# Will this change to a Trainium2 kernel pass its check?

The kernel runs 3 model parts in a row (aimv2, helium, llama1b) on the 8 cores of one Trainium2 chip. It is written with Tile and Bass and kept as a source tree under src/, which a build step joins into one file. The check builds it, runs it in the instruction-level simulator with the race detector on, and compares the outputs with a reference. The source before the change passes.

## The change

~~~diff
--- a/src/llama1b/outputs.py
+++ /dev/null
@@ -1,22 +0,0 @@
-from src.common.types import P
-def rows(a, t):
-    return a.yN[t], lambda r: a.yN[t][:, r, :], a.yn[t][:]
-def block(b, t):
-    return b.yN[t], lambda r: b.yN[t][:, r, :], b.ys[t][:]
-def y0(k, a, t):
-    return k.outs[0][t * P : (t + 1) * P, :].rearrange("p (r c) -> p r c", c=P), a.yN[t][:]
-def y1(k, b, t):
-    return k.outs[1][t * P : (t + 1) * P, :], b.yN[t][:]
-def send_first(k, a, b):
-    k.exchange.collect([rows(a, 1), rows(a, 2), rows(a, 3), block(b, 0)])
-def store_first(k, a, b):
-    k.exchange.store([y0(k, a, 1), y0(k, a, 2), y0(k, a, 3), y1(k, b, 0)])
-def send_last(k, a, b):
-    k.exchange.collect([rows(a, 0), block(b, 1), block(b, 2)])
-def store_last(k, a, b):
-    k.exchange.store([y0(k, a, 0), y1(k, b, 1), y1(k, b, 2)])
-def store_y2(k, c):
-    k.nc.sync.dma_start(k.outs[2][:, :], c.yN[:])
-def send_nothing_more(k):
-    k.exchange.close()
-
--- a/src/llama1b/project.py
+++ b/src/llama1b/project.py
@@ -10,6 +10,4 @@
     k.act.wait(n)
     k.give(k.act.add(nc.scalar.copy(c.ys[:], out)), BANK)
     k.act.over(k.bank[BANK], c.ys)
-def send(k, c):
-    k.exchange.gather(c.yN[:], c.ys[:], "R b c -> S b R c")
 
--- /dev/null
+++ b/src/outputs.py
@@ -0,0 +1,20 @@
+from src.common.types import P
+def rows(a, t):
+    return a.yN[t], lambda r: a.yN[t][:, r, :], a.yn[t][:]
+def block(b, t):
+    return b.yN[t], lambda r: b.yN[t][:, r, :], b.ys[t][:]
+def y0(k, a, t):
+    return k.outs[0][t * P : (t + 1) * P, :].rearrange("p (r c) -> p r c", c=P), a.yN[t][:]
+def y1(k, b, t):
+    return k.outs[1][t * P : (t + 1) * P, :], b.yN[t][:]
+def send_first(k, a, b):
+    k.exchange.collect([rows(a, 1), rows(a, 2), rows(a, 3), block(b, 0)])
+def store_first(k, a, b):
+    k.exchange.store([y0(k, a, 1), y0(k, a, 2), y0(k, a, 3), y1(k, b, 0)])
+def send_last(k, a, b, c):
+    k.exchange.gather(c.yN[:], c.ys[:], "R b c -> S b R c")
+    k.exchange.collect([rows(a, 0), block(b, 1), block(b, 2)])
+    k.exchange.close()
+def store_last(k, a, b, c):
+    k.exchange.store([y0(k, a, 0), y1(k, b, 1), (k.outs[2][:, :], c.yN[:]), y1(k, b, 2)])
+
--- a/src/schedule.py
+++ b/src/schedule.py
@@ -1,4 +1,5 @@
 from contextlib import ExitStack
+from src import outputs
 from src.aimv2 import attention as a_att
 from src.aimv2 import fold as a_fold
 from src.aimv2 import loads as a_loads
@@ -23,7 +24,6 @@
 from src.llama1b import enter as l_enter
 from src.llama1b import loads as l_loads
 from src.llama1b import mix as l_mix
-from src.llama1b import outputs as l_outputs
 from src.llama1b import plan as l_plan
 from src.llama1b import project as l_project
 from src.llama1b import qkv as l_qkv
@@ -109,13 +109,13 @@
         (l_enter.gain, c), (l_loads.load_cache, c, "v", [c.xg]), (l_loads.load_back, c, [c.xg]), (l_qkv.products, c, 0), (l_enter.sums, c), (l_enter.roots, c),
         (weights, b, 1, 0), (weights, b, 1, 1), (l_qkv.products, c, 1), (l_qkv.tables, c), (l_qkv.rotate, c), *mix(1),
         *keys[2:], (a_fold.rows, a, 3),
-        (l_scores.spread, c), *front(2)[:4], (l_scores.scores, c), (l_outputs.send_first, a, b), (l_outputs.store_first, a, b),
+        (l_scores.spread, c), *front(2)[:4], (l_scores.scores, c), (outputs.send_first, a, b), (outputs.store_first, a, b),
         *front(2)[4:], (l_scores.weights, c), (down, a, t0), (a_down.send, a, t0),
         (h_norm.tables, b, 2), (h_qkv.swap, b, 2), (h_qkv.values, b, 2), (l_mix.turn, c), (h_qkv.rotate, b, 2), (h_project.own_columns, a, b, 2),
         (warm, 4, 2), (l_mix.values, c), (l_mix.lift, c), (l_mix.send, c),
         (scores, b, 2, 0), (scores, b, 2, 1), (warm, 4, 2), (weights, b, 2, 0), (weights, b, 2, 1), *mix(2),
         (h_project.run, b, 1), (a_fold.run, a, t0), (a_fold.rows, a, t0),
-        (l_project.run, b, c), (l_project.send, c), (warm, 2, 8), (h_project.run, b, 2), (l_outputs.send_last, a, b), (l_outputs.send_nothing_more,),
-        (l_outputs.store_y2, c), (l_outputs.store_last, a, b),
+        (l_project.run, b, c), (warm, 2, 8), (h_project.run, b, 2),
+        (outputs.send_last, a, b, c), (outputs.store_last, a, b, c),
     ]
 
~~~

## Review

The change moves the gather of c.yN behind the last projection and puts the y2 store inside one exchange.store. Where are exchange, gather, collect, close and store defined and called across src/?

~~~text
$ grep -rnE 'exchange|def (gather|collect|close|store)\b' src
src/aimv2/project.py:18:    k.exchange.gather(p.x1R[t][:], p.x1s[t][:], "R p c -> S p R c")
src/aimv2/fold.py:16:    k.exchange.gather(p.zR[t - 1][:], p.ys[t][:], "R p c -> S p R c")
src/aimv2/attention.py:51:    k.exchange.gather(p.mixR[t][:], p.mixs[t][:], "R p c -> S p R c")
src/aimv2/mlp_down.py:22:    k.exchange.scatter(p.dnR[t][:], p.dns[t][:], "R p S c -> S p R c")
src/schedule.py:11:from src.common import arena, consts, exchange, gains
src/schedule.py:40:        with exchange.opened(tc, a.received + b.received + c.received, 32) as k.exchange, tc.manual_schedule():
src/common/core.py:13:        self.exchange = None
src/common/exchange.py:21:    def gather(self, received, sent, pattern):
src/common/exchange.py:25:    def close(self):
src/common/exchange.py:31:    def collect(self, moves):
src/common/exchange.py:40:    def store(self, pairs):
src/llama1b/mix.py:50:    k.exchange.gather(c.mixR[:], c.mixs[:], "R p h b -> S p R h b")
src/llama1b/outputs.py:11:    k.exchange.collect([rows(a, 1), rows(a, 2), rows(a, 3), block(b, 0)])
src/llama1b/outputs.py:13:    k.exchange.store([y0(k, a, 1), y0(k, a, 2), y0(k, a, 3), y1(k, b, 0)])
src/llama1b/outputs.py:15:    k.exchange.collect([rows(a, 0), block(b, 1), block(b, 2)])
src/llama1b/outputs.py:17:    k.exchange.store([y0(k, a, 0), y1(k, b, 1), y1(k, b, 2)])
src/llama1b/outputs.py:21:    k.exchange.close()
src/llama1b/project.py:14:    k.exchange.gather(c.yN[:], c.ys[:], "R b c -> S b R c")
src/llama1b/enter.py:17:    k.exchange.gather(c.xR[:], c.xs[:], "R p j c -> S p R j c")
src/helium/attention.py:51:    k.exchange.gather(b.mixR[t][:], b.mixs[t][:], "R p h c -> S p R h c")
~~~

The grep shows the definitions in src/common/exchange.py, lines 21 to 40, and src/llama1b/project.py line 14 as the old y2 gather. What do gather, collect, close and store wait on, and which engine issues each?

~~~text
$ cat -n src/common/exchange.py | sed -n '1,70p'
1	from contextlib import contextmanager
2	from concourse import mybir
3	from concourse.libnrt import ArmIdentity
4	from concourse.replica_groups import get_dma_mask_from_physical
5	from src.common.types import CORES, EVERYONE
6	NODE = 128
7	class Exchange:
8	    def __init__(self, tc, handle):
9	        self.tc, self.cc = tc, handle
10	        self.free = list(handle.sems)
11	        self.sent, self.count, self.sources = self.free.pop(0), 0, []
12	        self.where = {arm.logical: arm.pa for arm in (ArmIdentity(i, n=NODE) for i in range(NODE))}
13	        masks = [get_dma_mask_from_physical(self.where[r].phys, self.where[0].phys) for r in range(CORES)]
14	        self.arrivals = sum(bin(mask).count("1") for mask in masks)
15	    def broadcast(self, received, sent, **pattern):
16	        sem = self.free.pop(0)
17	        inc = self.cc.remote_dma_broadcast_einops(received, sent, remote_sem=sem, local_sem=self.sent, **pattern)
18	        self.count += self.tc.nc.gpsimd.remote_dma_broadcast_local_sem_inc
19	        self.sources.append(sent)
20	        self.cc.wait_inc(sem, inc, acquire=[received])
21	    def gather(self, received, sent, pattern):
22	        self.broadcast(received, sent, repeat=pattern)
23	    def scatter(self, received, sent, pattern):
24	        self.broadcast(received, sent, rearrange=pattern)
25	    def close(self):
26	        self.cc.wait_inc(self.sent, self.count, acquire_for_writing=self.sources, block_collective=True)
27	    def arms(self, engine):
28	        for arm in self.tc.SwitchCoreId([engine], n=NODE):
29	            rank = arm.logical % CORES
30	            yield arm, rank, self.where[arm.logical - rank]
31	    def collect(self, moves):
32	        sems = [self.free.pop(0) for _ in moves]
33	        for arm, rank, root in self.arms(mybir.EngineType.Pool):
34	            mask = get_dma_mask_from_physical(arm.pa.phys, root.phys)
35	            for sem, (_, slot, sent) in zip(sems, moves):
36	                self.cc.remote_dma(slot(rank), sent, remote_sem=sem, pid=root.pnc, routing_id=root.rid, dma_engine_mask=mask)
37	            if rank == 0:
38	                for sem, (buffer, _, _) in zip(sems, moves):
39	                    self.cc.wait_inc(sem, self.arrivals, acquire=[buffer[:]])
40	    def store(self, pairs):
41	        for _, rank, _ in self.arms(mybir.EngineType.SP):
42	            if rank == 0:
43	                for dst, src in pairs:
44	                    self.tc.nc.sync.dma_start(dst, src)
45	@contextmanager
46	def opened(tc, buffers, count):
47	    with tc.collective(replica_groups=EVERYONE, shared_outs=[b[:] for b in buffers], sems=count) as handle:
48	        yield Exchange(tc, handle)
~~~

Lines 15 to 44 show that gather calls cc.wait_inc on its own remote semaphore and appends its source for close, and that store issues on nc.sync only under rank 0. The moved gather belongs to src/llama1b/project.py line 14, per the first grep. Which engine writes c.ys before the gather, and by what is that write ordered for a later reader?

~~~text
$ cat -n src/llama1b/project.py | sed -n '1,20p'
1	from src.common import matmul
2	from src.llama1b.config import KT, OUT, SEQS
3	BANK = 3
4	def run(k, b, c):
5	    nc, out = k.nc, k.bank[BANK][0:SEQS, 0:OUT]
6	    k.take(k.pe, BANK)
7	    matmul.accumulate(nc, out, [(c.mixR[:, i // 2, i % 2, :], c.wo[:, i, :]) for i in range(KT)], stop=False)
8	    n = k.pe.add(nc.tensor.matmul(out, k.consts.pick[:], b.ys[0][:], start=False, stop=True))
9	    k.pe.over(c.mixR, c.wo, b.ys[0])
10	    k.act.wait(n)
11	    k.give(k.act.add(nc.scalar.copy(c.ys[:], out)), BANK)
12	    k.act.over(k.bank[BANK], c.ys)
13	def send(k, c):
14	    k.exchange.gather(c.yN[:], c.ys[:], "R b c -> S b R c")
~~~

project.py lines 10 to 12 show nc.scalar copying PSUM bank 3 into c.ys and marking it through k.act.over. What does the list in src/schedule.py put between the copy and the moved gather?

~~~text
$ cat -n src/schedule.py | sed -n '80,122p'
80	        CUT, (gains.turn, 7, 2), CUT, (warm, 4, 3),
81	        (sq, a, t1, k.dve), (h_loads.load_front, b, 1, [a.sq[1]]), (h_loads.load_back, b, [a.sq[1]]),
82	        (u, a, t1, 0), (sums, a, t1), (roots, a, t1), (u, a, t1, 1), (act, a, t1), (o, a, t0), (o_send, a, t0),
83	        (sq, a, t2, k.dve), (u, a, t2, 0), (sums, a, t2), (roots, a, t2), (turn, a, t1), (warm, 2, 1),
84	        (down, a, t1), (a_down.send, a, t1), (u, a, t2, 1), (act, a, t2), (sq, a, t3, k.act), (h_weights.add_up, b, (0, 1)),
85	        (u, a, t3, 0), (sums, a, t3), (roots, a, t3), (turn, a, t2), (down, a, t2), (a_down.send, a, t2),
86	        (a_fold.run, a, t1), (a_fold.send, a, t1), (h_weights.add_up, b, range(2, 8)),
87	        (u, a, t3, 1), (sq, a, t0, k.act), (h_weights.angles, b), (act, a, t3), (u, a, t0, 0), (sums, a, t0), (roots, a, t0), (u, a, t0, 1),
88	    ]
89	def helium(k, a, b, c):
90	    u, act, turn, down, sq, sums, roots = a_up.products, a_up.activate, a_up.turn, a_down.run, a_up.squares, a_up.sums, a_up.roots
91	    t0, t3 = 0, 3
92	    def rotate(t):
93	        return [(h_norm.tables, b, t), (h_qkv.swap, b, t), (h_qkv.values, b, t), (h_qkv.rotate, b, t), (h_project.own_columns, a, b, t)]
94	    def mix(t):
95	        return [(h_att.mix, b, t, 0), (h_att.mix, b, t, 1), (h_att.send, b, t)]
96	    def front(t):
97	        return [(h_norm.squares, a, b, t), (h_qkv.products, a, b, t, 0), (h_norm.sums, b, t), (h_norm.roots, b, t),
98	                (h_qkv.products, a, b, t, 1), (h_qkv.rounded, b, t)]
99	    scores, weights = h_att.scores, h_att.weights
100	    keys = l_cache.steps(k, c)
101	    return [
102	        *front(0)[:1], (l_loads.load_cache, c, "k", [b.sq[0]]), (l_loads.load_front, c, [b.sq[0]]),
103	        *front(0)[1:], (a_fold.run, a, 2), (a_fold.send, a, 2), (act, a, t0), *rotate(0), (turn, a, t3), (warm, 2, 1),
104	        (scores, b, 0, 0), (scores, b, 0, 1), (warm, 2, 2), (weights, b, 0, 0), (warm, 2, 1), (weights, b, 0, 1), (turn, a, t0), (warm, 2, 2), *mix(0),
105	        (down, a, t3), (a_down.send, a, t3), *front(1), (warm, 2, 10),
106	        (h_project.run, b, 0), (l_enter.pick, b, c), (l_enter.send, c),
107	        (a_fold.run, a, t3), (a_fold.send, a, t3), *rotate(1), keys[0], (scores, b, 1, 0), (scores, b, 1, 1), keys[1],
108	        (a_fold.rows, a, 1), (a_fold.rows, a, 2),
109	        (l_enter.gain, c), (l_loads.load_cache, c, "v", [c.xg]), (l_loads.load_back, c, [c.xg]), (l_qkv.products, c, 0), (l_enter.sums, c), (l_enter.roots, c),
110	        (weights, b, 1, 0), (weights, b, 1, 1), (l_qkv.products, c, 1), (l_qkv.tables, c), (l_qkv.rotate, c), *mix(1),
111	        *keys[2:], (a_fold.rows, a, 3),
112	        (l_scores.spread, c), *front(2)[:4], (l_scores.scores, c), (l_outputs.send_first, a, b), (l_outputs.store_first, a, b),
113	        *front(2)[4:], (l_scores.weights, c), (down, a, t0), (a_down.send, a, t0),
114	        (h_norm.tables, b, 2), (h_qkv.swap, b, 2), (h_qkv.values, b, 2), (l_mix.turn, c), (h_qkv.rotate, b, 2), (h_project.own_columns, a, b, 2),
115	        (warm, 4, 2), (l_mix.values, c), (l_mix.lift, c), (l_mix.send, c),
116	        (scores, b, 2, 0), (scores, b, 2, 1), (warm, 4, 2), (weights, b, 2, 0), (weights, b, 2, 1), *mix(2),
117	        (h_project.run, b, 1), (a_fold.run, a, t0), (a_fold.rows, a, t0),
118	        (l_project.run, b, c), (l_project.send, c), (warm, 2, 8), (h_project.run, b, 2), (l_outputs.send_last, a, b), (l_outputs.send_nothing_more,),
119	        (l_outputs.store_y2, c), (l_outputs.store_last, a, b),
120	    ]
~~~

The change adds src/outputs.py directly below src and imports it with "from src import outputs". Which files exist in src/?

~~~text
$ wc -l src/*
    1 src/NAME
   51 src/aimv2/attention.py
   11 src/aimv2/config.py
   26 src/aimv2/fold.py
   27 src/aimv2/loads.py
   22 src/aimv2/mlp_down.py
   84 src/aimv2/mlp_up.py
   42 src/aimv2/norm.py
   65 src/aimv2/plan.py
   18 src/aimv2/project.py
   39 src/aimv2/qkv.py
  206 src/build.py
   39 src/common/arena.py
   53 src/common/consts.py
   28 src/common/core.py
   48 src/common/exchange.py
   24 src/common/gains.py
   45 src/common/lanes.py
   15 src/common/matmul.py
   14 src/common/norms.py
   24 src/common/places.py
   21 src/common/play.py
    9 src/common/softmax.py
   27 src/common/stream.py
   11 src/common/types.py
    7 src/common/warm.py
   51 src/helium/attention.py
   12 src/helium/config.py
   16 src/helium/loads.py
   43 src/helium/norm.py
   44 src/helium/plan.py
   20 src/helium/project.py
   54 src/helium/qkv.py
   17 src/helium/weights.py
   22 src/llama1b/cache.py
   12 src/llama1b/config.py
   37 src/llama1b/enter.py
   19 src/llama1b/loads.py
   50 src/llama1b/mix.py
   21 src/llama1b/outputs.py
   57 src/llama1b/plan.py
   14 src/llama1b/project.py
   41 src/llama1b/qkv.py
   57 src/llama1b/scores.py
   14 src/main.py
  120 src/schedule.py
 1678 total
~~~

The printed lines of schedule.py end at the send and store entries, and the file list shows src/common/play.py. How does play issue them, and does it sort the entries by engine or insert waits?

~~~text
$ cat -n src/common/play.py | sed -n '1,21p'
1	CUT = "cut"
2	OUTSIDE = ("send", "store", "load")
3	def play(k, name, steps):
4	    inside, count = [], 0
5	    def flush():
6	        nonlocal count
7	        if inside:
8	            with k.section(f"{name}{count}"):
9	                for fn, *args in inside:
10	                    fn(k, *args)
11	            inside.clear()
12	            count += 1
13	    for step in steps:
14	        if step == CUT:
15	            flush()
16	        elif step[0].__name__.split("__")[-1].startswith(OUTSIDE):
17	            flush()
18	            step[0](k, *step[1:])
19	        else:
20	            inside.append(step)
21	    flush()
~~~

Schedule line 118 places h_project.run for tile 2 ahead of the moved gather; its file is src/helium/project.py. Which PSUM bank and engines does that run use?

~~~text
$ cat -n src/helium/project.py | sed -n '1,20p'
1	from src.common import matmul
2	from src.common.types import P, ds
3	from src.helium.config import HEADS, OUT, OUT_KT
4	BANK = (2, 5, 4)
5	def own_columns(k, a, b, t):
6	    b.at["owned", t] = k.pool.add(k.nc.gpsimd.tensor_copy(b.zown[t][:], a.zR[t][:, ds(k.own_slot, 2), :]))
7	    k.pool.over(b.zown[t], a.zR[t])
8	def run(k, b, t):
9	    nc, number = k.nc, BANK[t]
10	    out = k.bank[number][:, 0:OUT]
11	    k.take(k.pe, number)
12	    k.pe.wait(b.at["owned", t])
13	    matmul.accumulate(nc, out, [(b.mixR[t][:, i // HEADS, i % HEADS, :], b.wo[:, i, :]) for i in range(OUT_KT)], stop=False)
14	    for j in range(2):
15	        inst = nc.tensor.matmul(out[:, j * P : (j + 1) * P], b.zown[t][:, j, :], k.consts.ident[:], start=False, stop=j == 1)
16	    n = k.pe.add(inst)
17	    k.pe.over(b.mixR[t], b.wo, b.zown[t])
18	    k.act.wait(n)
19	    b.at["projected", t] = k.give(k.act.add(nc.scalar.copy(b.ys[t][:], out)), number)
20	    k.act.over(k.bank[number], b.ys[t])
~~~

project.py line 12 of llama1b calls k.act.over with c.ys, and the lanes behind it are not yet shown. What do add, wait and over do in src/common/lanes.py, and does over release a tile or only mark it?

~~~text
$ cat -n src/common/lanes.py | sed -n '1,45p'
1	from contextlib import contextmanager
2	from dataclasses import dataclass
3	@dataclass(frozen=True)
4	class Mark:
5	    lane: "Lane"
6	    section: int
7	    n: int
8	class Lane:
9	    def __init__(self, tc, engine, name):
10	        self.engine, self.sem = engine, tc.alloc_semaphore(name)
11	        self.n, self.section, self.done = 0, 0, None
12	    def begin(self, section, done):
13	        self.n, self.section, self.done = 0, section, done
14	    def add(self, inst):
15	        inst.then_inc(self.sem, 1)
16	        self.n += 1
17	        return Mark(self, self.section, self.n)
18	    def wait(self, *marks):
19	        for m in marks:
20	            if m is not None and m.section == self.section:
21	                self.engine.wait_ge(m.lane.sem, m.n)
22	    def over(self, *tensors):
23	        self.done.setdefault((self.sem, self.n), []).extend(t[:] for t in tensors)
24	class Lanes:
25	    def __init__(self, tc):
26	        nc = tc.nc
27	        self.tc, self.sections = tc, 0
28	        self.touched = {}
29	        self.pe = Lane(tc, nc.tensor, "pe")
30	        self.act = Lane(tc, nc.scalar, "act")
31	        self.dve = Lane(tc, nc.vector, "dve")
32	        self.pool = Lane(tc, nc.gpsimd, "pool")
33	        self.all = (self.pe, self.act, self.dve, self.pool)
34	    @contextmanager
35	    def section(self, name):
36	        self.sections += 1
37	        self.touched.clear()
38	        done = {}
39	        for lane in self.all:
40	            lane.begin(self.sections, done)
41	        with self.tc.tile_critical(name=name, done=done):
42	            yield
43	            for lane in self.all:
44	                if lane.n:
45	                    lane.over(*self.touched.values())
~~~

The file list shows src/common/core.py with 28 lines, which holds k.take and k.give. What do they do?

~~~text
$ cat -n src/common/core.py | sed -n '1,28p'
1	from src.common.arena import Arena
2	from src.common.consts import Consts
3	from src.common.lanes import Lanes
4	from src.common.stream import Stream
5	class Core(Lanes):
6	    def __init__(self, tc, ins, outs, stack):
7	        super().__init__(tc)
8	        self.nc, self.ins, self.outs = tc.nc, ins, outs
9	        self.arena = Arena(tc.nc, stack)
10	        self.bank = self.arena.bank
11	        self.consts = Consts(self.arena, self.touched)
12	        self.stream = Stream(tc)
13	        self.exchange = None
14	        self.held, self.busy = {}, set()
15	    def take(self, lane, *names):
16	        self.wait_for(lane, *names)
17	        for name in names:
18	            if isinstance(name, int):
19	                assert name not in self.busy, f"bank {name} is still in use"
20	                self.busy.add(name)
21	    def wait_for(self, lane, *names):
22	        assert not self.busy & set(names), f"of banks {names} one is still in use"
23	        lane.wait(*(self.held.get(name) for name in names))
24	    def give(self, mark, *names):
25	        for name in names:
26	            self.held[name] = mark
27	            self.busy.discard(name)
28	        return mark
~~~

play.py lines 4 to 21 flush a section at each name starting with send, store or load, so dropping l_project.send merges l_project.run, warm and h_project.run for tile 2 into one section. core.py lines 15 to 28 pass the held mark of a bank to lane.wait, which skips a mark of another section (lanes.py line 20). The hazards are banks reused inside the merged section, its waits, and rank-0 storing. Which banks does a_fold take?

~~~text
$ cat -n src/aimv2/fold.py | sed -n '1,26p'
1	from src.common import matmul
2	from src.common.arena import wide
3	from src.common.types import ALU, CORES, P
4	BANK = (4, 2, 2, 2)
5	def run(k, p, t):
6	    nc, number, bank = k.nc, BANK[t], k.bank[BANK[t]]
7	    out = bank[:, 0:P]
8	    k.take(k.pe, number)
9	    n = k.pe.add(matmul.accumulate(nc, out, [(k.consts.ident[:], p.dnR[t][:, r, :]) for r in range(CORES)]))
10	    k.pe.over(p.dnR[t])
11	    k.dve.wait(n)
12	    p.at["folded", t] = n = k.dve.add(nc.vector.tensor_tensor(p.ys[t][:], out, p.x1f[t][:], ALU.add))
13	    k.give(n, number)
14	    k.dve.over(bank, p.x1f[t], p.ys[t])
15	def send(k, p, t):
16	    k.exchange.gather(p.zR[t - 1][:], p.ys[t][:], "R p c -> S p R c")
17	def rows(k, p, t):
18	    nc, number, bank = k.nc, BANK[t], k.bank[BANK[t]]
19	    out = wide(bank)[:, 0:P]
20	    k.take(k.pe, number)
21	    k.pe.wait(p.at["folded", t])
22	    n = k.pe.add(nc.tensor.transpose(out, p.ys[t][:], k.consts.ident[:]))
23	    k.pe.over(p.ys[t])
24	    k.act.wait(n)
25	    k.give(k.act.add(nc.scalar.copy(p.yn[t][:], out)), number)
26	    k.act.over(bank, p.yn[t])
~~~

In the merged section fold.py takes bank 4, helium/project.py line 11 waits on its ACT mark, and l_project uses bank 3. What wait_inc and the arms do is still open. Where does lib/concourse define these?

~~~text
$ grep -rnE 'def (wait_inc|tile_critical|SwitchCoreId|remote_dma|remote_dma_broadcast_einops|collective|manual_schedule)\b|block_collective|acquire_for_writing' lib/concourse
(library or docs, not printed)
~~~

The lib grep pointed to tile.py lines 727 to 806 for wait_inc. Does it execute on Pool or only announce, and who then holds the wait for a reader that sits in one arm only?

~~~text
$ cat -n lib/concourse/tile.py | sed -n '727,806p'
(library or docs, not printed)
~~~

tile.py lines 727 to 806 say that wait_inc on one of a block's own semaphores (not a kept one), without block_collective, executes nothing itself, and that what this core reads or writes afterwards in the buffers in acquire= waits for the arrivals, as do some other instructions listed there. exchange.py lines 40 to 44 store on rank 0 alone, while the old y2 store ran on each core; after the change ranks 1 to 7 show no reader of c.yN. Two points stay open: comparison of y2 beyond rank 0 and arrivals at kernel end. Does the changed kernel pass?

## Verdict

1. The change moves the c.yN gather behind h_project.run(b, 2), stores y2 on rank 0 only, and moves outputs.py; the names still begin with send and store.
2. play.py flushed a section at l_project.send. Now h_project.run(b, 1), a_fold.run, a_fold.rows, l_project.run, warm and h_project.run(b, 2) share one section. Bank 4 is reused there: fold.py lines 13 and 25 give a DVE and then an ACT mark, and helium/project.py line 11 takes the bank behind the ACT mark, whose section now matches. Banks 5 and 3 each have one user.
3. The ACT copy lists c.ys in done (llama1b/project.py lines 11 and 12), so the later gather waits for that copy.
4. Semaphore slots pop in the same order, gather then collect; close still follows with the same count, so Pool's order holds no cycle.
5. c.yN is announced outside the arms; its reader in rank 0's SP arm waits by data dependency (tile.py lines 739 to 759).
6. Open, and the largest risk: ranks 1 to 7 no longer read c.yN or write outs[2]. y0 and y1 were already stored on rank 0 alone, so the comparison likely reads rank 0; arrivals at kernel end stay open. Likely outcome: passes.

Forecast: passes.

## The check

~~~text
tile_stack_aimv2_helium_llama1b.py: 44 modules, 1513 lines
Relative error of output 0 in the simulator: 4.038e-03
Relative error of output 1 in the simulator: 6.257e-03
Relative error of output 2 in the simulator: 7.531e-03
1 passed
~~~

## What the pass rests on

The check passed, with output 2 at a relative error of 7.531e-03. Within the merged section bank 4 passes from a_fold.rows to h_project.run(b, 2) by k.take. Does matmul.accumulate add any wait of its own on PE?

~~~text
$ cat -n src/common/matmul.py | sed -n '1,15p'
1	from src.common.types import P
2	def accumulate(nc, out, pairs, start=True, stop=True):
3	    pairs = list(pairs)
4	    inst = None
5	    for i, (lhsT, rhs) in enumerate(pairs):
6	        inst = nc.tensor.matmul(out, lhsT, rhs, start=start and i == 0, stop=stop and i == len(pairs) - 1)
7	    return inst
8	def turn_blocks(nc, out, src, ident, widths):
9	    inst = None
10	    rows = src.shape[0]
11	    for j, (first, w) in enumerate(widths):
12	        inst = nc.tensor.transpose(out[0:w, j, :], src[:, first : first + w], ident[0:rows, 0:rows])
13	    return inst
14	def even_blocks(n):
15	    return [(j * P, P) for j in range(n)]
~~~

fold.py line 4, helium/project.py line 4 and llama1b/project.py line 3 name banks; the schedule's merged section holds these and warm. Where else in src/ does a PE lane wait?

~~~text
$ grep -rnE 'pe\.wait|k\.pe, |lane\.wait|"blank"' src
src/aimv2/norm.py:32:    k.pe.wait(p.at["scaled", t])
src/aimv2/norm.py:38:    lane.wait(p.at["turned", t])
src/aimv2/project.py:7:    k.take(k.pe, t)
src/aimv2/fold.py:8:    k.take(k.pe, number)
src/aimv2/fold.py:20:    k.take(k.pe, number)
src/aimv2/fold.py:21:    k.pe.wait(p.at["folded", t])
src/aimv2/attention.py:8:    k.take(k.pe, t)
src/aimv2/attention.py:9:    k.pe.wait(p.at["q"], p.at["k"])
src/aimv2/attention.py:27:    k.take(k.pe, number)
src/aimv2/attention.py:28:    k.pe.wait(n)
src/aimv2/attention.py:35:    lane.wait(p.at["turned", t])
src/aimv2/attention.py:43:    k.take(k.pe, number)
src/aimv2/attention.py:44:    k.pe.wait(p.at["copied", t], p.at["v"])
src/aimv2/mlp_down.py:7:    k.pe.wait(p.at["turned", t])
src/aimv2/mlp_down.py:10:        k.take(k.pe, BANKS[t][g])
src/aimv2/mlp_down.py:16:        lane.wait(n)
src/aimv2/mlp_up.py:28:        k.take(k.pe, GATE[t], UP[t])
src/aimv2/mlp_up.py:31:        k.pe.wait(p.at.get(("gained", id(p.wg), j)), p.at.get(("gained", id(p.wu), j)))
src/aimv2/mlp_up.py:39:    k.take(k.pe, number)
src/aimv2/mlp_up.py:40:    k.pe.wait(p.at["squared", t])
src/aimv2/mlp_up.py:76:    k.take(k.pe, TURN[i])
src/aimv2/mlp_up.py:77:    k.pe.wait(p.at["hidden", t])
src/aimv2/qkv.py:16:    pe.wait(*(p.at["copied", t] for t in range(TILES)))
src/aimv2/qkv.py:19:        pe.wait(p.at["gained", i])
src/common/warm.py:3:    k.wait_for(k.pe, number, "blank")
src/common/gains.py:19:    k.take(k.pe, number)
src/common/core.py:23:        lane.wait(*(self.held.get(name) for name in names))
src/common/consts.py:16:    "blank": ([P, 512], BF16),
src/common/consts.py:31:    k.give(k.dve.add(nc.vector.memset(c.blank[:], 0.0)), "blank")
src/llama1b/mix.py:6:    nc, pe, dve = k.nc, k.pe, k.dve
src/llama1b/mix.py:9:    pe.wait(c.at["weighed"])
src/llama1b/mix.py:21:    nc, pe, dve = k.nc, k.pe, k.dve
src/llama1b/mix.py:24:    pe.wait(c.at["weights turned"], c.at["vnew"])
src/llama1b/mix.py:37:    nc, pe, act = k.nc, k.pe, k.act
src/llama1b/mix.py:40:    pe.wait(c.at["mixed"])
src/llama1b/project.py:6:    k.take(k.pe, BANK)
src/llama1b/enter.py:7:    k.take(k.pe, BANK)
src/llama1b/enter.py:8:    k.pe.wait(b.at["projected", 0])
src/llama1b/enter.py:27:    k.take(k.pe, BANK)
src/llama1b/enter.py:28:    k.pe.wait(c.at["squared"])
(63 lines in all)
~~~

The printed lines do not show whether the race detector sees PSUM banks. Which lines of the library name its RaceCondition?

~~~text
$ grep -rnE 'RaceCondition|race.*(PSUM|psum)|(PSUM|psum).*race' lib/concourse
(library or docs, not printed)
~~~

race_detector.pyi lines 41 to 44 name RaceCondition and PsumBankConflict; which memories are watched was not shown. matmul.accumulate adds no wait. Is the wait of k.take on bank 4, for tile 2, what orders its matmul behind that ACT copy?

After the merge a_fold.rows(a, 0) and h_project.run(b, 2) lie in one section and both use bank 4. The ACT copy at fold.py line 25 reads the bank; the PE matmuls at helium/project.py lines 13 to 15 overwrite it. Between the instructions of a tile_critical body Tile adds no waits (docs/trainium-docs/programming-models/02-tile.md), so k.take at line 11 supplies the order from the held ACT mark. Without it for tile 2, PE can write bank 4 while ACT still reads it, and the race detector should report a data race there.

~~~diff
--- a/src/helium/project.py
+++ b/src/helium/project.py
@@ -8,7 +8,8 @@
 def run(k, b, t):
     nc, number = k.nc, BANK[t]
     out = k.bank[number][:, 0:OUT]
-    k.take(k.pe, number)
+    if t < 2:
+        k.take(k.pe, number)
     k.pe.wait(b.at["owned", t])
     matmul.accumulate(nc, out, [(b.mixR[t][:, i // HEADS, i % HEADS, :], b.wo[:, i, :]) for i in range(OUT_KT)], stop=False)
     for j in range(2):
~~~

The build should succeed and the run should end in a data race: RaceCondition or its PSUM kind on bank4, between the ACT copy of a_fold.rows (fold.py line 25) and a PE matmul of h_project.run.

~~~text
tile_stack_aimv2_helium_llama1b.py: 44 modules, 1514 lines
E   concourse.bass_interp.WorkerRaceCondition: Worker process crashed during simulation: 2 (exit code 1), 3 (exit code 1), 4 (exit code 1), 5 (exit code 1), 6 (exit code 1), 7 (exit code 1), 8 (exit code 1)
E   Worker 2 raised bass_rust.PsumBankConflict: PSUM bank conflict (core 1): PE WRITE(bank4) and the earlier Activation READ(bank4) both use PSUM bank 4, partitions 0-31, and nothing orders them: the earlier instruction is Activation instruction #92 and engine PE is only synchronized with Activation instructions through #90. Two engines may not access one 2048-byte PSUM bank within the same 32-partition quadrant at the same time, reads included and whether or not their bytes overlap (here partitions 0-127 on Activation and 0-127 on PE): the bank is one single-ported RAM per partition and the hardware does not arbitrate. On trn2 the NEFF runs to completion and NRT reports TRAINIUM_NC_ERROR_TYPE_PSUM_COLLISION (NRT_EXEC_COMPLETED_WITH_ERR, code 1004), a colliding read can return corrupted data and a colliding Activation or DVE write is mostly dropped; measured for every pairing of a PE write, an Activation read or write and a DVE read or write in one block, clean across quadrants and across banks. Order the two with a semaphore wait, or put them on different banks. (neuron-cc's schedul
E   Prior Instruction I-2900 : ACT TensorCopy wait:S[pe]>=140 out=[dt.bfloat16@timed_kernel/a_yn0_163_set:[[128, 128], [1, 128]]] in=[dt.bfloat16@bank4_set:[[1024, 128], [1, 128]]]  update:S[act]++1 layer=timed_kernel
E   Current Instruction I-2928 :  PE Matmult wait:S[collective_24_88]>=16 out=[dt.float32@bank4_set:[[512, 128], [1, 256]]] in=[dt.bfloat16@timed_kernel/h_wo_224_set:[[4096, 128], [1, 256]], dt.bfloat16@timed_kernel/h_mixR2_284_set:[[2048, 128], [1, 128]]] start_tensor_calc=True stop_tensor_calc=False tile_size=(128, 128) tile_position=(0, 0)  layer=timed_kernel
E   Prior READ AP: PhysicalAccessPattern(ap=[[1024, 128], [1, 128]], offset=0, dtype=dt.bfloat16, dynamic_ap_info=None, memref='bank4', memsetref='bank4_set', shape_register=None, bass_ap=None)
E   Current WRITE AP: PhysicalAccessPattern(ap=[[512, 128], [1, 256]], offset=0, dtype=dt.float32, dynamic_ap_info=None, memref='bank4', memsetref='bank4_set', shape_register=None, bass_ap=None)
E   Prior Instruction Traceback:
E     File "test_sim_stack_aimv2_helium_llama1b.py", line 1161, in test_tile_stack_aimv2_helium_llama1b
E       _rtest()
E     File "test_sim_stack_aimv2_helium_llama1b.py", line 867, in test_tile_stack_aimv2_helium_llama1b
E       _ret = tile_stack_aimv2_helium_llama1b_kernel(tc, ins, outs)
E     File "src/main.py:14, in tile_stack_aimv2_helium_llama1b_kernel
E       schedule__run(tc, ins, outs)
E     File "src/schedule.py:43, in schedule__run
E       common_play__play(k, "helium", schedule__helium(k, a, b, c))
E     File "src/common/play.py:17, in common_play__play
E       flush()
E     File "src/common/play.py:10, in flush
E       fn(k, *args)
E     File "src/aimv2/fold.py:25, in aimv2_fold__rows
E       k.give(k.act.add(nc.scalar.copy(p.yn[t][:], out)), number)
E   Current Instruction Traceback:
E     File "test_sim_stack_aimv2_helium_llama1b.py", line 1161, in test_tile_stack_aimv2_helium_llama1b
E       _rtest()
E     File "test_sim_stack_aimv2_helium_llama1b.py", line 867, in test_tile_stack_aimv2_helium_llama1b
E       _ret = tile_stack_aimv2_helium_llama1b_kernel(tc, ins, outs)
E     File "src/main.py:14, in tile_stack_aimv2_helium_llama1b_kernel
E       schedule__run(tc, ins, outs)
E     File "src/schedule.py:43, in schedule__run
E       common_play__play(k, "helium", schedule__helium(k, a, b, c))
E     File "src/common/play.py:17, in common_play__play
E       flush()
E     File "src/common/play.py:10, in flush
E       fn(k, *args)
E     File "src/helium/project.py:14, in helium_project__run
E       common_matmul__accumulate(nc, out, [(b.mixR[t][:, i // helium_config__HEADS, i % helium_config__HEADS, :], b.wo[:, i, :]) for i in range(helium_config__OUT_KT)], stop=False)
E     File "src/common/matmul.py:6, in common_matmul__accumulate
E       inst = nc.tensor.matmul(out, lhsT, rhs, start=start and i == 0, stop=stop and i == len(pairs) - 1)
E   (The other workers' errors are in this exception's `raised`, and on stderr.)
1 failed
~~~

## Why

Removing l_project.send, at which play.py flushed, puts a_fold.rows(a, 0) and h_project.run(b, 2) into one section. Both use PSUM bank 4. The ACT copy at fold.py line 25 gives the bank with its mark, and k.take at helium/project.py line 11 makes PE wait for that mark on the semaphore act. With that take skipped for tile 2, worker 2 raised PsumBankConflict between this copy and a matmul of h_project.run; the changed kernel with it passed. The runs do not isolate why the later c.yN gather or the rank-0 y2 store is safe.

To carry away: before the change these two users of bank 4 lay in different sections, where lanes.py line 20 skips the mark, and the kernel passed; in one section it passed with that wait and failed without it.

Read before the verdict: src/common/exchange.py:1-70, src/llama1b/project.py:1-20, src/schedule.py:80-122, src/common/play.py:1-21, src/helium/project.py:1-20, src/common/lanes.py:1-45, src/common/core.py:1-28, src/aimv2/fold.py:1-26, lib/concourse/tile.py:727-806.
